# Will this change to a Trainium2 kernel pass its check?

The kernel runs 3 model parts in a row (pe, gru, lumina) on the 8 cores of one Trainium2 chip. It is written with Tile and Bass and kept as a source tree under src/, which a build step joins into one file. The check builds it, runs it in the instruction-level simulator with the race detector on, and compares the outputs with a reference. The source before the change passes.

## The change

~~~diff
--- a/src/common/norm.py
+++ b/src/common/norm.py
@@ -12,13 +12,15 @@
     k.act.after(k.act, m)
     m = k.act.mark(nc.scalar.activation(out=rstd, in_=ln, func=ACT.Exp, scale=-0.5))
     return m
-def feature_norm(k, x, x_mark, parts, c, sq, ln, rstd, chunks, n, width, eps, banks, out, gain, bias, free=None):
+def feature_norm(k, x, x_mark, parts, c, sq, ln, rstd, chunks, n, width, eps, banks, out, gain, bias, idle=None):
     nc, sb = k.nc, k.sb
     total = sums(k, parts, banks[0], n)
     mean = sb.bank(banks[0])[:, 0:n].unsqueeze(1).broadcast_to([P, chunks, n])
     k.dve.after(k.pe, total)
     k.dve.after(k.dve, x_mark)
     centred = k.dve.mark(nc.vector.scalar_tensor_tensor(out=c, in0=mean, scalar=-1.0 / width, in1=x, op0=ALU.mult, op1=ALU.add))
+    if idle:
+        idle(0)
     k.act.after(k.dve, centred)
     half = chunks // 2
     squares = []
@@ -26,13 +28,13 @@
         m = k.act.mark(nc.scalar.activation(out=sq[:, a:b], in_=c[:, a:b], func=ACT.Square))
         squares += [(sq[:, i], k.act, m) for i in range(a, b)]
     total = sums(k, squares, banks[1], n)
+    if idle:
+        idle(1)
     m = root(k, banks[1], n, total, width, eps, ln, rstd)
     k.dve.after(k.act, m)
     k.dve.after(k.dve, centred)
     m = k.dve.mark(nc.vector.tensor_mul(c, c, rstd.unsqueeze(1).broadcast_to([P, chunks, n])))
     k.dve.after(k.dve, m)
-    if free:
-        k.dve.after(*free)
     for i in range(chunks):
         inst = nc.vector.tensor_scalar(out=out[:, i], in0=c[:, i], scalar1=gain(i), scalar2=bias(i), op0=ALU.mult, op1=ALU.add)
     return k.dve.mark(inst)
--- a/src/common/vectors.py
+++ b/src/common/vectors.py
@@ -46,16 +46,13 @@
         at = COL[name][0]
         for i, src in enumerate((a, b)):
             batch.load(engine, k.sb.v_rows[at : at + 1, 64 * i : 64 * i + 64], ins[src][:].rearrange("(r p) -> r p", r=1))
-def turn(k, batch, bank, free):
+def turn(k, batch, bank):
     nc, sb = k.nc, k.sb
     n = N_ALL
     ps = sb.bank_bf(bank)[:, 0:n]
     batch.done(k.pe)
-    k.pe.after(*free)
-    m = k.pe.mark(nc.tensor.transpose(ps, sb.v_rows[0:n, :], sb.k_ident[0:n, 0:n]))
-    k.dve.after(k.pe, m)
-    m = k.dve.mark(nc.vector.tensor_copy(sb.v_cols[:, 0:n], ps))
-    k.dve.after(k.dve, m)
-    nc.vector.tensor_mul(sb.v_bols[:, :], col(k, "pe_b_o", 0, 8), col(k, "pe_ls_a", 0, 8))
-    return k.dve.mark(nc.vector.tensor_mul(sb.v_bdls[:, :], col(k, "pe_b_down", 0, 8), col(k, "pe_ls_m", 0, 8)))
+    k.act.after(k.pe, k.pe.mark(nc.tensor.transpose(ps, sb.v_rows[0:n, :], sb.k_ident[0:n, 0:n])))
+    k.pool.after(k.act, k.act.mark(nc.scalar.copy(sb.v_cols[:, 0:n], ps)))
+    nc.gpsimd.tensor_mul(sb.v_bols[:, :], col(k, "pe_b_o", 0, 8), col(k, "pe_ls_a", 0, 8))
+    return k.pool.chain(nc.gpsimd.tensor_mul(sb.v_bdls[:, :], col(k, "pe_b_down", 0, 8), col(k, "pe_ls_m", 0, 8)))
 
--- a/src/lumina/enter.py
+++ b/src/lumina/enter.py
@@ -12,7 +12,7 @@
     copier.after(k.pe, k.pe.mark(inst))
     copy = k.nc.scalar.copy if copier is k.act else k.nc.vector.tensor_copy
     return copier.mark(copy(out.rearrange("p c t -> p (c t)"), ps))
-def norm_and_send(k, g, rows_mark):
+def norm_and_send(k, g, rows_mark, behind):
     nc, sb = k.nc, k.sb
     y = sb.g_y1[0:32, 1]
     k.dve.after(k.act, rows_mark)
@@ -31,7 +31,7 @@
     k.pe.after(k.dve, g.tails[6])
     x = turn(k, y, (k.act, rows_mark), BANK_X, sb.l_xT[:, :, :], k.act)
     k.pool.after(k.dve, turn(k, sb.l_n[0:32, :], (k.dve, n), BANK_N, sb.l_nT[:, :, :], k.dve))
-    k.x.gather("nall", sb.l_nall[:, :, :, :].rearrange("p r c t -> p r (c t)"), sb.l_nT[:, :, :].rearrange("p c t -> p (c t)"), (k.pool, "mod"))
+    k.x.gather("nall", sb.l_nall[:, :, :, :].rearrange("p r c t -> p r (c t)"), sb.l_nT[:, :, :].rearrange("p c t -> p (c t)"), (k.pool, behind))
     return x
 def load_angles(k):
     batch = Batch(k.tc, "l_angles")
--- a/src/lumina/layer.py
+++ b/src/lumina/layer.py
@@ -4,23 +4,17 @@
     for key, out, in_ in load.projection_weights(k):
         k.stream.push(key, out, in_, [(k.pe, k.up_done[7])])
 def prefetch_late(k):
-    for key, out, in_ in (*load.mod_weights(k), *load.mlp_weights(k)):
+    for key, out, in_ in load.mlp_weights(k):
         k.stream.push(key, out, in_, [(k.pe, k.down_done)])
 class Beside:
     def __init__(self, k):
-        self.k, self.mark = k, None
-        self.silu = mod.condition(k)
-        self.batch, self.angles = enter.load_angles(k), None
-    def part(self, first, count):
-        self.mark = mod.columns(self.k, self.silu, first, count)
-        if first + count == 9:
-            mod.send(self.k, self.mark)
+        self.k, self.batch, self.angles = k, enter.load_angles(k), None
     def turn_angles(self, first):
         self.angles = enter.tables(self.k, self.batch, first)
         self.k.pe.after(self.k.act, self.angles)
     def calls(self, first):
         free = []
-        return [lambda: free.extend(first()), lambda: self.turn_angles(free)] + [lambda i=i: self.part(3 * i, 3) for i in range(3)]
+        return [lambda: free.extend(first()), lambda: self.turn_angles(free)]
 def heads(k, early, angles, x, y1):
     sb = k.sb
     y1.send(k, 0, 64, sb.g_y1[0:64, 0], (k.act, early()))
--- a/src/lumina/load.py
+++ b/src/lumina/load.py
@@ -9,8 +9,9 @@
     loads.append(("l_w_o1", sb.l_w_o[0:64, 1], ins["lumina_w_o"][128:192, :]))
     return loads
 def mod_weights(k):
-    src = rows(k, "lumina_w_mod")
-    return [(f"l_mod{i}", k.sb.l_w_mod[:, :, 384 * i : 384 * i + 384], src[:, :, 384 * i : 384 * i + 384]) for i in range(3)]
+    sb, src = k.sb, rows(k, "lumina_w_mod")
+    parts = ((sb.l_w_mod1, 768, 256), (sb.l_w_mod0, 0, 768), (sb.l_w_mod2, 1024, 128))
+    return [(f"l_mod{i}", dst[:, :, :], src[:, :, at : at + n]) for i, (dst, at, n) in enumerate(parts)]
 def mlp_weights(k):
     sb = k.sb
     return [(n, dst, rows(k, src)) for n, dst, src in (
--- a/src/lumina/mod.py
+++ b/src/lumina/mod.py
@@ -1,25 +1,30 @@
 from src.common import vectors
-from src.common.names import ACT, ALU, P
+from src.common.names import ACT, P
 from src.lumina.config import GAIN_A, GAIN_M, KC
 BANK = 7
 def vector(k, which, c=0, count=1):
     at = KC * which + c
     return k.sb.l_mod[:, :, :].rearrange("p r j -> p (r j)")[:, at : at + count]
-def condition(k):
+def condition(k, cols):
     nc, sb = k.nc, k.sb
     cond = vectors.col(k, "lumina_cond", 0, KC)
-    k.dve.after(k.act, k.act.mark(nc.scalar.activation(out=sb.l_th[:, :], in_=cond, func=ACT.Tanh, scale=0.5)))
-    k.dve.chain(nc.vector.scalar_tensor_tensor(out=sb.l_th[:, :], in0=sb.l_th[:, :], scalar=1.0, in1=cond, op0=ALU.add, op1=ALU.mult))
-    return k.dve.mark(nc.vector.tensor_scalar_mul(sb.l_silu[:, :], sb.l_th[:, :], 0.5))
+    k.act.after(*cols)
+    k.pool.after(*cols)
+    k.pool.after(k.act, k.act.mark(nc.scalar.activation(out=sb.l_th[:, :], in_=cond, func=ACT.Tanh, scale=0.5)))
+    k.pool.chain(nc.gpsimd.tensor_mul(sb.l_c0[:, :], sb.l_th[:, :], cond))
+    k.pool.chain(nc.gpsimd.tensor_add(sb.l_c0[:, :], sb.l_c0[:, :], cond))
+    return k.pool.mark(nc.gpsimd.tensor_scalar_mul(sb.l_silu[:, :], sb.l_c0[:, :], 0.5))
+def chunk(k, j, silu):
+    nc, sb = k.nc, k.sb
+    w, key, at = (sb.l_w_mod0, "l_mod1", j) if j < 6 else (sb.l_w_mod1, "l_mod0", j - 6) if j < 8 else (sb.l_w_mod2, "l_mod2", 0)
+    k.pe.after(k.pool, silu)
+    k.stream.wait(k.pe, key)
+    for c in range(KC):
+        inst = nc.tensor.matmul(sb.bank(BANK)[:, j : j + 1], lhsT=w[:, c, at * P : (at + 1) * P], rhs=sb.l_silu[:, c : c + 1], start=(c == 0), stop=(c == KC - 1))
+    return inst
 def columns(k, silu, first, count):
-    nc, sb = k.nc, k.sb
-    ps = sb.bank(BANK)
-    k.pe.after(k.dve, silu)
     for j in range(first, first + count):
-        if j % 3 == 0:
-            k.stream.wait(k.pe, f"l_mod{j // 3}")
-        for c in range(KC):
-            inst = nc.tensor.matmul(ps[:, j : j + 1], lhsT=sb.l_w_mod[:, c, j * P : (j + 1) * P], rhs=sb.l_silu[:, c : c + 1], start=(c == 0), stop=(c == KC - 1))
+        inst = chunk(k, j, silu)
     return k.pe.mark(inst)
 def send(k, mark):
     nc, sb = k.nc, k.sb
--- a/src/lumina/plan.py
+++ b/src/lumina/plan.py
@@ -6,16 +6,19 @@
 ROWS = (
     ("l_w_qkv", W0, (P, 12, 576), BF, "down", "l_qkv"),
     ("l_w_o", W0 + 13824, (P, 2, 1536), BF, "down", "l_wo"),
-    ("l_w_mod", W0 + 19968, (P, 12, 1152), BF, "gru", "gru"),
+    ("l_w_mod0", A0 + 29184, (P, 12, 768), BF, "wo", "wo"),
+    ("l_w_mod1", 4096, (P, 12, 256), BF, "att", "wo"),
+    ("l_w_mod2", A0 + 20736, (P, 12, 128), BF, "wo", "wo"),
     ("l_w_gate", W0 + 47616, (P, 12, 512), BF, "gru", "l_ff"),
     ("l_w_up", W0 + 59904, (P, 12, 512), BF, "gru", "l_ff"),
     ("l_w_down", W0 + 72192, (P, 4, 1536), BF, "gru", "l_down"),
-    ("l_silu", 3264, (P, 12), BF, "start", "gru"),
+    ("l_silu", 3264, (P, 12), BF, "start", "wo"),
     ("l_modown", 3296, (P, 9), F32, "start", "gru"),
     ("l_mod", 3360, (P, 8, 9), F32, "start", "end"),
     ("l_g1", 3648, (P, 12), F32, "start", "end"),
     ("l_g2", 3712, (P, 12), F32, "start", "end"),
     ("l_th", 3776, (P, 12), F32, "start", "gru"),
+    ("l_c0", 3872, (P, 12), F32, "start", "gru"),
     ("l_n", L0, (P, 768), BF, "l_in", "l_in"),
     ("l_nT", L0 + 1536, (P, 6, 32), BF, "l_in", "l_in"),
     ("l_nall", L0 + 2304, (P, 8, 6, 32), BF, "gru_out", "l_in"),
--- a/src/pe/first.py
+++ b/src/pe/first.py
@@ -43,6 +43,6 @@
         if i is not None:
             marks[i] = project.products(k, p, i, CHUNKS[i], [(k.act, n.copied[t - 1]), (k.dve, scaled)])
             project.raw(k, p, i, CHUNKS[i][3], marks[i])
-    k.norms, p.blank = n, blank(k)
+    k.norms, p.blank, p.last = n, blank(k), marks[2][2]
     return p
 
--- a/src/pe/layer.py
+++ b/src/pe/layer.py
@@ -1,8 +1,11 @@
 from src.common import consts, tables, vectors
 from src.common.lines import Batch
+from src.common.warm import warm
 from src.gru import layer as gru_layer
 from src.lumina import layer as lumina_layer
-from src.pe import attention, first, load, mlp, output
+from src.lumina import load as lumina_load
+from src.lumina import mod
+from src.pe import attention, first, load, mlp, output, project
 from src.pe.config import TILES
 class Loads:
     def __init__(self, k):
@@ -31,10 +34,22 @@
     load.own_rows(k, loads.own)
     for key, out, in_ in load.down_weights(k)[4:]:
         k.stream.push(key, out, in_, [(k.dve, k.norms.rows[TILES - 1])])
+    for key, out, in_ in lumina_load.mod_weights(k)[:1]:
+        k.stream.push(key, out, in_, [(k.pe, projected.last)])
+    k.cols = vectors.turn(k, loads.late, project.BANK_SPARE)
+    silu = mod.condition(k, (k.pool, k.cols))
     s = attention.run(k, projected)
-    cols = vectors.turn(k, loads.late, 0, s.max_ring.read[s.max_ring.count - 2])
     x_mark = output.own_transposed(k, loads.own, (2, 3), (s.max_ring.read[s.max_ring.count - 1],) * 2)
-    h2 = output.run(k, x_mark, s)
+    for key, out, in_ in lumina_load.mod_weights(k)[1:]:
+        k.stream.push(key, out, in_, [(k.dve, x_mark)])
+    def idle(i):
+        if i == 0:
+            k.pe.after(k.dve, s.divided[2, 1])
+            k.mod = mod.columns(k, silu, 0, 9)
+        else:
+            warm(k, 6, 8)
+            mod.send(k, k.mod)
+    h2 = output.run(k, x_mark, s, idle)
     tables.use(k, tables.GELU)
     act, x2_mark = mlp.up(k, h2)
     tables.use(k, tables.GATES)
--- a/src/pe/output.py
+++ b/src/pe/output.py
@@ -16,10 +16,11 @@
         k.dve.after(k.pe, k.pe.mark(inst))
         mark = k.dve.mark(nc.vector.tensor_copy(sb.pe_xT[:, 4 * half : 4 * half + 4], ps))
     return mark
-def run(k, x_mark, attention):
+def run(k, x_mark, attention, idle):
     nc, sb = k.nc, k.sb
     bias = sb.v_bols[:, :].unsqueeze(2).broadcast_to([P, KC, OWN])
     k.dve.after(k.dve, x_mark)
+    k.dve.after(k.pool, k.cols)
     for h in range(2):
         k.dve.after(k.pe, attention.weighed[2, 9, h])
     added = k.dve.mark(nc.vector.tensor_tensor(out=sb.pe_x2[:, :, :], in0=sb.pe_xT[:, :, :], in1=bias, op=ALU.add))
@@ -44,6 +45,6 @@
     k.wo_done = k.pe.n
     return norm.feature_norm(
         k, sb.pe_x2[:, :, :], read[KC - 1], parts, sb.pe_c[:, :, :], sb.pe_sq[:, :, :], sb.pe_rstd[:, 1], sb.pe_rstd[:, 0], KC, OWN, WIDTH,
-        sb.k_eps[:, 0:1], BANKS_NORM, sb.pe_h2[:, :, :], lambda i: vectors.col(k, "pe_g_m", i), lambda i: vectors.col(k, "pe_b_m", i),
+        sb.k_eps[:, 0:1], BANKS_NORM, sb.pe_h2[:, :, :], lambda i: vectors.col(k, "pe_g_m", i), lambda i: vectors.col(k, "pe_b_m", i), idle,
     )
 
--- a/src/schedule.py
+++ b/src/schedule.py
@@ -18,7 +18,7 @@
             y0.send(k, 128, 32, sb.pe_y0n[0:32, 1], (k.dve, narrow))
             return (k.act, wide), (k.dve, narrow)
         g, late, early = gru.run(k, entry, beside.calls(rows_of_y0))
-        x = enter.norm_and_send(k, g, late)
+        x = enter.norm_and_send(k, g, late, y0.pieces[-1])
         y1.send(k, 64, 32, sb.g_y1[0:32, 1], (k.act, late))
         y0.arrived(k, k.sp)
     y0.store(k, k.outs[0], 10, 0)
~~~

## Review

The diff places l_w_mod0, l_w_mod1 and l_w_mod2 in src/lumina/plan.py at A0 + 29184, 4096 and A0 + 20736, alive from phases "wo" and "att". Which tiles and phases of src/pe/plan.py hold those bytes?

~~~text
$ cat -n src/pe/plan.py | sed -n '1,75p'
1	from src.common.names import BF, F32, P
2	W_QKV, W_O, W_UP, W_DN, A0 = 4096, 10240, 26624, 92160, 157696
3	X_TILES = W_DN + 45056
4	DN_HEAD = 16
5	ROWS = (
6	    ("w_qkv", W_QKV, (P, 3, 8, P), BF, "start", "qkv"),
7	    ("w_o", W_O, (P, 8, 1024), BF, "start", "wo"),
8	    ("w_up", W_UP, (P, 8, 8, 512), BF, "start", "up"),
9	    ("w_dn", W_DN, (P, DN_HEAD, 1024), BF, "start", "down"),
10	    ("w_dn_tail", W_DN + DN_HEAD * 2048, (P, 32 - DN_HEAD, 1024), BF, "att", "down"),
11	    ("pe_x", X_TILES, (P, 10, 1024), BF, "start", "qkv"),
12	    ("pe_hT", A0, (P, 8, 1280), BF, "start", "qkv"),
13	    ("pe_hn", W_DN + 32768, (P, 4, 1024), BF, "start", "qkv"),
14	    ("pe_qb", A0 + 24576, (P, 2, 512), BF, "start", "qkv"),
15	    ("pe_t1", A0 + 26624, (P, 2, 512), BF, "start", "qkv"),
16	    ("pe_t2", W_DN + 40960, (P, 2, 512), BF, "start", "qkv"),
17	    ("pe_cvb", A0 + 28672, (P, P), F32, "start", "qkv"),
18	    ("pe_qa", A0 + 29184, (P, 2, 1280), BF, "start", "att"),
19	    ("pe_ka", A0 + 34304, (P, 2, 1280), BF, "start", "att"),
20	    ("pe_va", A0 + 39424, (P, 10, 256), BF, "start", "att"),
21	    ("pe_cosT", A0 + 44544, (P, 1280), BF, "start", "qkv"),
22	    ("pe_sinT", A0 + 47104, (P, 1280), BF, "start", "qkv"),
23	    ("pe_mixall", A0 + 49664, (P, 8, 160), BF, "start", "wo"),
24	    ("v_bqkv", A0 + 53504, (1, 3, P), BF, "start", "qkv"),
25	    ("pe_angn", A0 + 52224, (P, 2, 10, 32), BF, "start", "qkv"),
26	    ("pe_angx", W_DN + 43008, (P, 8, 2, 32, 2), BF, "start", "qkv"),
27	    ("pe_PT0", A0, (P, 10, 512), BF, "att", "att"),
28	    ("pe_PT1", A0 + 10240, (P, 10, 512), BF, "att", "att"),
29	    ("pe_m2", A0 + 20480, (P, 2, 8, 2), F32, "att", "att"),
30	    ("pe_m1", A0 + 20608, (P, 2, 8), F32, "att", "att"),
31	    ("pe_ln", A0 + 20672, (P, 512), F32, "att", "att"),
32	    ("pe_rl", A0 + 22720, (P, 512), F32, "att", "att"),
33	    ("pe_mix", A0 + 24768, (P, 8, 160), BF, "att", "wo"),
34	    ("pe_xo", A0 + 44544, (P, 2, 1024), BF, "att", "att"),
35	    ("pe_xT", A0 + 52224, (P, 8, 160), BF, "att", "wo"),
36	    ("pe_x2", A0, (P, 8, 160), F32, "wo", "down"),
37	    ("pe_x2b", A0 + 5120, (P, 8, 160), BF, "wo", "wo"),
38	    ("pe_c", A0 + 7680, (P, 8, 160), F32, "wo", "wo"),
39	    ("pe_sq", A0 + 12800, (P, 8, 160), BF, "wo", "wo"),
40	    ("pe_h2", A0 + 15360, (P, 8, 160), BF, "wo", "up"),
41	    ("pe_rstd", A0 + 17920, (P, 2, 160), F32, "wo", "wo"),
42	    ("pe_hid", A0 + 29184, (P, 32, 160), BF, "up", "down"),
43	    ("pe_y0", A0 + 19200, (P, 8, 160), BF, "down", "gru_out"),
44	    ("pe_y0n", A0 + 21760, (P, 2, 1024), BF, "down", "gru"),
45	)
~~~

The plan shows l_w_mod1 (12*256*2 = 6144 bytes at 4096) on w_qkv's bytes, l_w_mod0 on pe_qa, pe_ka, pe_va and pe_xo, and l_w_mod2 on pe_ln and pe_rl. Open hazards: those overwrites, the stream's counts, a block on the loading queue, DVE or PE order at idle, and v_cols readers. How does src/pe/layer.py order pushes?

~~~text
$ cat -n src/pe/layer.py | sed -n '1,60p'
1	from src.common import consts, tables, vectors
2	from src.common.lines import Batch
3	from src.gru import layer as gru_layer
4	from src.lumina import layer as lumina_layer
5	from src.pe import attention, first, load, mlp, output
6	from src.pe.config import TILES
7	class Loads:
8	    def __init__(self, k):
9	        tc = k.tc
10	        self.early, self.late, self.consts, self.qkv = (Batch(tc, n) for n in ("early", "late", "consts", "qkv"))
11	        self.angles, self.own = Batch(tc, "angles"), Batch(tc, "own")
12	        self.x = [Batch(tc, f"x{t}") for t in range(TILES)]
13	def start(k):
14	    loads = Loads(k)
15	    load.x_tiles(k, loads.x)
16	    consts.load(k, loads.consts)
17	    load.projection_weights(k, loads.qkv)
18	    vectors.load_early(k, loads.early)
19	    load.angles(k, loads.angles)
20	    vectors.load_late(k, loads.late)
21	    return loads
22	def run(k):
23	    nc, sb = k.nc, k.sb
24	    loads = start(k)
25	    loads.x[TILES - 1].done(k.sp)
26	    for key, out, in_ in (*load.output_weights(k), *load.up_weights(k), *load.down_weights(k)[:4]):
27	        k.stream.push(key, out, in_)
28	    projected = first.run(k, loads)
29	    for which in range(2):
30	        k.sp.after(projected.turns[2, which].adder, projected.turns[2, which].done)
31	    load.own_rows(k, loads.own)
32	    for key, out, in_ in load.down_weights(k)[4:]:
33	        k.stream.push(key, out, in_, [(k.dve, k.norms.rows[TILES - 1])])
34	    s = attention.run(k, projected)
35	    cols = vectors.turn(k, loads.late, 0, s.max_ring.read[s.max_ring.count - 2])
36	    x_mark = output.own_transposed(k, loads.own, (2, 3), (s.max_ring.read[s.max_ring.count - 1],) * 2)
37	    h2 = output.run(k, x_mark, s)
38	    tables.use(k, tables.GELU)
39	    act, x2_mark = mlp.up(k, h2)
40	    tables.use(k, tables.GATES)
41	    for line in (k.act, k.dve):
42	        k.x.departed(line, k.x.sent)
43	    gru_layer.prefetch(k)
44	    lumina_layer.prefetch_early(k)
45	    entry = gru_layer.Entry(k, gru_layer.small_loads(k, [(k.pe, k.wo_done)]))
46	    return mlp.down(k, act, x2_mark, entry.chunk), entry
~~~

The diff pushes the three mod loads through k.stream and waits on them by key in mod.chunk. How does k.stream issue a push, which semaphore counts it, and can another load satisfy its wait? The path is guessed from the name k.stream and from src/common/lines.py, whose import stands in the diff's context.

~~~text
$ cat -n src/common/stream.py | sed -n '1,60p'
1	LANES = 6
2	class Stream:
3	    def __init__(self, tc, sp):
4	        self.sp = sp
5	        self.sems = [tc.alloc_semaphore(f"stream_{i}") for i in range(LANES)]
6	        self.count = 0
7	        self.at = {}
8	    def push(self, key, out, in_, free=()):
9	        i, lane = self.count, self.count % LANES
10	        if i >= LANES:
11	            self.sp.e.wait_ge(self.sems[lane], 16 * (i // LANES))
12	        for line, mark in free:
13	            self.sp.after(line, mark)
14	        self.sp.e.dma_start(out=out, in_=in_).then_inc(self.sems[lane], 16)
15	        self.at[key] = i
16	        self.count += 1
17	    def wait(self, line, key):
18	        i = self.at[key]
19	        lane, value = i % LANES, 16 * (i // LANES + 1)
20	        name = f"stream_{lane}"
21	        if line.seen.get(name, 0) < value:
22	            line.e.wait_ge(self.sems[lane], value)
23	            line.seen[name] = value
~~~

stream.py shows a push waits for the previous load of its lane and that keys name the count, so the swapped keys l_mod0 and l_mod1 match mod.chunk. The l_w_mod1 load overwrites w_qkv after projected.last. In src/pe/first.py, is marks[2][2] behind the last reader of w_qkv?

~~~text
$ cat -n src/pe/first.py | sed -n '1,50p'
1	from src.common import rope
2	from src.pe import norm, project
3	from src.pe.config import CHUNKS, TILES, columns
4	LAST = {3: 0, 7: 1, 9: 2}
5	IDLE = {1: 3, 2: 3, 3: 3, 6: 2, 7: 3, 9: 2}
6	def blank(k):
7	    nc, sb = k.nc, k.sb
8	    k.pool.chain(nc.gpsimd.memset(sb.pe_va[:, :, 64:192], 1.0))
9	    k.pool.chain(nc.gpsimd.memset(sb.pe_qa[64:128, :, :], 0.0))
10	    return k.pool.chain(nc.gpsimd.memset(sb.pe_ka[64:128, :, :], 1.0))
11	def run(k, loads):
12	    sb = k.sb
13	    n, p = norm.Norm(), project.Chunks()
14	    loads.consts.done(k.pe)
15	    jobs = [(sb.pe_angn[:, i, c[0] : c[0] + c[1]], columns(out, c)) for c in CHUNKS for i, out in enumerate((sb.pe_cosT, sb.pe_sinT))]
16	    tables = rope.Tables(sb.pe_angx, (4, 5))
17	    norm.stats(k, n, 0, loads.x[0])
18	    norm.rows(k, n, 0)
19	    norm.stats(k, n, 1, loads.x[1])
20	    norm.rows(k, n, 1)
21	    norm.scale(k, n, 0)
22	    norm.turn(k, n, 0, (0, 1), project.BANK_SPARE, 10)
23	    marks = {}
24	    for t in range(2, TILES + 4):
25	        if t < TILES:
26	            norm.stats(k, n, t, loads.x[t])
27	            norm.rows(k, n, t)
28	        if t - 1 < TILES:
29	            norm.scale(k, n, t - 1)
30	            norm.turn(k, n, t - 1, (0, 1), project.BANK_SPARE, IDLE.get(t - 1, 0))
31	        if t == 3:
32	            scaled, bias = project.fold(k, loads.qkv, loads.early)
33	            loads.angles.done(k.pool)
34	        if 3 <= t < 6:
35	            tables.add(k, *jobs[2 * t - 6])
36	            tables.add(k, *jobs[2 * t - 5])
37	        i = LAST.get(t - 3)
38	        if i is not None:
39	            k.pe.after(k.act, tables.copied[5])
40	            project.turn(k, p, i, CHUNKS[i], tables.copied[5], k.dve if i == 2 else k.pool)
41	            project.values(k, p, i, CHUNKS[i], marks[i][2], bias)
42	        i = LAST.get(t - 1)
43	        if i is not None:
44	            marks[i] = project.products(k, p, i, CHUNKS[i], [(k.act, n.copied[t - 1]), (k.dve, scaled)])
45	            project.raw(k, p, i, CHUNKS[i][3], marks[i])
46	    k.norms, p.blank = n, blank(k)
47	    return p
~~~

This opens the other side of project.products, called in the first.py hunk, and project.BANK_SPARE, which the diff gives to vectors.turn. Which instructions read w_qkv, what do the marks cover, and what is BANK_SPARE?

~~~text
$ cat -n src/pe/project.py | sed -n '1,80p'
1	from src.common import rope
2	from src.common.names import ACT, ALU, P
3	from src.pe.config import CHUNKS, KC
4	BANK_Q, BANK_K, BANKS_TURN, BANK_V, BANK_SPARE = 2, 3, (4, 5), 6, 7
5	def fold(k, weights, early):
6	    nc, sb = k.nc, k.sb
7	    weights.done(k.pe)
8	    early.done(k.pe)
9	    ps, pv = sb.bank(BANK_Q), sb.bank(BANK_K)[:, 0:P]
10	    for i in range(2):
11	        for c in range(KC):
12	            nc.tensor.matmul(ps[:, i : i + 1], lhsT=sb.w_qkv[:, i, c], rhs=sb.v_ba[:, c : c + 1], start=(c == 0), stop=False)
13	        inst = nc.tensor.matmul(ps[:, i : i + 1], lhsT=sb.v_bqkv[:, i], rhs=sb.k_ones[0:1, 0:1], start=False, stop=True)
14	    qk = k.pe.mark(inst)
15	    for c in range(KC):
16	        nc.tensor.matmul(pv, lhsT=sb.v_ba[:, c : c + 1].broadcast_to([P, P]), rhs=sb.w_qkv[:, 2, c], start=(c == 0), stop=False)
17	    v = k.pe.mark(nc.tensor.matmul(pv, lhsT=sb.k_ones[0:1, :], rhs=sb.v_bqkv[:, 2], start=False, stop=True))
18	    early.done(k.dve)
19	    gains = k.dve.mark(nc.vector.tensor_copy(sb.v_gaf[:, :], sb.v_ga[:, :]))
20	    k.dve.after(k.pe, qk)
21	    nc.vector.tensor_copy(sb.v_cqk[:, :], ps[:, 0:2])
22	    k.act.after(k.pe, v)
23	    bias = k.act.mark(nc.scalar.copy(sb.pe_cvb[:, :], pv))
24	    k.dve.after(k.pe, v)
25	    k.dve.after(k.dve, gains)
26	    for c in range(KC):
27	        inst = nc.vector.tensor_scalar_mul(sb.w_qkv[:, :, c], sb.w_qkv[:, :, c], sb.v_gaf[:, c : c + 1])
28	    return k.dve.mark(inst), bias
29	class Chunks:
30	    def __init__(self):
31	        self.raw, self.turns, self.values = {}, {}, {}
32	def products(k, s, i, chunk, ready):
33	    nc, sb = k.nc, k.sb
34	    _, _, t0, n, _, _ = chunk
35	    for line, mark in ready:
36	        k.pe.after(line, mark)
37	    marks = []
38	    for which, bank in enumerate((BANK_Q, BANK_K)):
39	        ps = sb.bank(bank)[:, 0:n]
40	        k.pe.after(k.act, s.raw.get((i - 1, which)))
41	        for c in range(KC):
42	            inst = nc.tensor.matmul(ps, lhsT=sb.w_qkv[:, which, c], rhs=sb.pe_hT[:, c, t0 : t0 + n], start=(c == 0), stop=(c == KC - 1))
43	        marks.append(k.pe.mark(inst))
44	    ps = sb.bank(BANK_V)[:, 0:n]
45	    k.pe.after(k.dve, s.values.get(i - 1))
46	    for t in range(n // P):
47	        for c in range(KC):
48	            at = t0 + t * P
49	            inst = nc.tensor.matmul(ps[:, t * P : (t + 1) * P], lhsT=sb.pe_hT[:, c, at : at + P], rhs=sb.w_qkv[:, 2, c], start=(c == 0), stop=(c == KC - 1))
50	    marks.append(k.pe.mark(inst))
51	    return marks
52	def raw(k, s, i, n, marks):
53	    for which, bank in enumerate((BANK_Q, BANK_K)):
54	        k.act.after(k.pe, marks[which])
55	        before = s.turns.get((i - 1, which))
56	        if before:
57	            k.act.after(k.pool, before.cos)
58	        s.raw[i, which] = k.act.mark(
59	            k.nc.scalar.activation(out=k.sb.pe_qb[:, which, 0:n], in_=k.sb.bank(bank)[:, 0:n], func=ACT.Identity, bias=k.sb.v_cqk[:, which : which + 1], scale=1.0)
60	        )
61	def turn(k, s, i, chunk, tables, adder):
62	    sb = k.sb
63	    _, _, t0, n, _, _ = chunk
64	    cols = slice(t0, t0 + n)
65	    k.pool.after(k.act, tables)
66	    k.dve.after(k.act, tables)
67	    for which, dst in enumerate((sb.pe_qa, sb.pe_ka)):
68	        outs = [(slice(0, 64), dst[0:64, 0, cols]), (slice(64, 128), dst[0:64, 1, cols])]
69	        before = s.turns.get((i - 1, which))
70	        s.turns[i, which] = rope.rotate(
71	            k, sb.pe_qb[:, which, 0:n], (k.act, s.raw[i, which]), n, sb.pe_cosT[:, cols], sb.pe_sinT[:, cols], BANKS_TURN[which],
72	            (k.dve, before.sin if before else None), sb.pe_t1[:, which, 0:n], sb.pe_t2[:, which, 0:n], before, outs, adder,
73	        )
74	def values(k, s, i, chunk, mark, bias):
75	    nc, sb = k.nc, k.sb
76	    _, _, t0, n, _, _ = chunk
77	    ps = sb.bank(BANK_V)[:, 0:n].rearrange("p (t f) -> p t f", f=P)
78	    a, tiles = t0 // P, n // P
79	    k.dve.after(k.pe, mark)
80	    k.dve.after(k.act, bias)
~~~

The diff loads l_w_mod0 and l_w_mod2 after x_mark and runs the mod columns after divided[2, 1]. In src/pe/attention.py, where are pe_qa, pe_ka, pe_va, pe_ln and pe_rl last read, in which engine order, and which banks are used after the new vectors.turn?

~~~text
$ cat -n src/pe/attention.py | sed -n '1,80p'
1	from src.common import softmax, tables
2	from src.common.names import AXIS, P
3	from src.pe.config import CHUNKS, SCALE, TILES
4	PIECES = ((0, 640), (640, 640))
5	BANKS_MAX, BANKS_SCORE, BANKS_OUT = (0, 2), (4, 5), (6, 7)
6	class State:
7	    def __init__(self):
8	        self.max_ring, self.score_ring = softmax.Pass(BANKS_MAX), softmax.Pass(BANKS_SCORE)
9	        self.rows, self.max_done, self.weighed, self.divided = {}, {}, {}, {}
10	def max_units(k, s, j):
11	    sb, nc = k.sb, k.nc
12	    _, _, t0, n, _, _ = CHUNKS[j]
13	    tiles = n // P
14	    def unit(h, t, i):
15	        q = sb.pe_qa[:, h, t0 + t * P : t0 + (t + 1) * P]
16	        k0, width = PIECES[i]
17	        softmax.max_unit(k, s.max_ring, q, sb.pe_ka[:, h], k0, width, sb.pe_m2[:, j % 2, h * 4 + t, i : i + 1])
18	    def finish():
19	        k.dve.after(*s.max_ring.read[s.max_ring.count - 1])
20	        for h in range(2):
21	            m = sb.pe_m1[:, j % 2, 4 * h : 4 * h + tiles]
22	            mark = k.dve.mark(nc.vector.reduce_max(out=m, in_=sb.pe_m2[:, j % 2, 4 * h : 4 * h + tiles], axis=AXIS.X))
23	            s.rows[j, h] = softmax.max_rows(k, m, mark, tiles, s.max_ring, sb.pe_qa[64:65, h, t0 : t0 + n])
24	    units = [lambda h=h, t=t, i=i: unit(h, t, i) for h in range(2) for t in range(tiles) for i in range(2)]
25	    return units + [finish]
26	def weigh(k, s, j, beside):
27	    sb, nc = k.sb, k.nc
28	    _, _, t0, n, each, own = CHUNKS[j]
29	    probs = (sb.pe_PT0, sb.pe_PT1)
30	    units = [(t, h) for t in range(TILES) for h in range(2)]
31	    scored, beside = {}, list(beside)
32	    for i in range(len(units) + 2):
33	        if i < len(units):
34	            t, h = units[i]
35	            k.pe.after(k.act, s.rows[j, h])
36	            free = (k.pe, s.weighed.get((j - 1, t, h)))
37	            scored[i] = softmax.score_unit(k, s.score_ring, sb.pe_qa[:, h, t0 : t0 + n], sb.pe_ka[:, h, t * P : (t + 1) * P], n, SCALE, probs[h][:, t, 0:n], free)
38	        if beside:
39	            beside.pop(0)()
40	        if i >= 2:
41	            t, h = units[i - 2]
42	            if t == 0:
43	                k.pe.after(k.dve, s.divided.get((j - 1, h)))
44	            s.weighed[j, t, h] = softmax.value_unit(k, sb.bank(BANKS_OUT[h])[:, 0:n], sb.pe_va[:, t, h * P : h * P + P], probs[h][:, t, 0:n], scored[i - 2], t == 0, t == TILES - 1)
45	    for rest in beside:
46	        rest()
47	    last = TILES - 1
48	    outs = [(BANKS_OUT[h], s.weighed[j, last, h], h == 1) for h in range(2)]
49	    inverse = softmax.inverse_sums(k, outs, n, sb.pe_ln, sb.pe_rl, (k.dve, s.divided.get((j - 1, 1))))
50	    k.dve.after(k.act, inverse)
51	    for h in range(2):
52	        mine = slice(64 * h, 64 * h + 64)
53	        k.dve.after(k.pe, s.weighed[j, last, h])
54	        src = sb.bank(BANKS_OUT[h])[mine, 0:n].rearrange("p (c w) -> p c w", w=each)
55	        rec = sb.pe_rl[mine, 0:n].rearrange("p (c w) -> p c w", w=each)
56	        s.divided[j, h] = k.dve.mark(nc.vector.tensor_mul(sb.pe_mix[mine, :, own : own + each], src, rec))
57	    k.pool.after(k.dve, s.divided[j, 1])
58	    k.x.scatter(f"mix{j}", sb.pe_mixall[:, :, own : own + each], sb.pe_mix[:, :, own : own + each])
59	def run(k, p):
60	    s = State()
61	    last = len(CHUNKS) - 1
62	    for i in range(len(CHUNKS)):
63	        for which in range(2):
64	            k.pe.after(p.turns[i, which].adder, p.turns[i, which].done)
65	    k.pe.after(k.dve, p.values[last])
66	    k.pe.after(k.pool, p.blank)
67	    tables.use(k, tables.ATTENTION)
68	    for unit in max_units(k, s, 0):
69	        unit()
70	    for j in range(len(CHUNKS)):
71	        weigh(k, s, j, max_units(k, s, j + 1) if j + 1 < len(CHUNKS) else ())
72	    return s
~~~

The diff passes idle and x_mark into src/pe/output.py. Where do own_transposed and run read pe_xo and pe_xT, which engine orders lie between x_mark and the attention readers, and which banks do they hold?

~~~text
$ cat -n src/pe/output.py | sed -n '1,50p'
1	from src.common import norm, vectors
2	from src.common.names import ALU, P
3	from src.pe.config import EPS, KC, OWN, WIDTH
4	BANKS = (0, 1, 2, 3)
5	BANKS_NORM = (4, 5)
6	def own_transposed(k, batch, banks, free):
7	    nc, sb = k.nc, k.sb
8	    batch.done(k.pe)
9	    for half in range(2):
10	        ps = sb.bank_bf(banks[half])[:, 0 : 4 * OWN].rearrange("p (k t) -> p k t", k=4)
11	        k.pe.after(*free[half])
12	        for i in range(4):
13	            c = 4 * half + i
14	            nc.tensor.transpose(ps[:, i, 0:P], sb.pe_xo[:, 0, c * P : (c + 1) * P], sb.k_ident[:, :])
15	            inst = nc.tensor.transpose(ps[:, i, P:OWN], sb.pe_xo[0:32, 1, c * P : (c + 1) * P], sb.k_ident[0:32, 0:32])
16	        k.dve.after(k.pe, k.pe.mark(inst))
17	        mark = k.dve.mark(nc.vector.tensor_copy(sb.pe_xT[:, 4 * half : 4 * half + 4], ps))
18	    return mark
19	def run(k, x_mark, attention):
20	    nc, sb = k.nc, k.sb
21	    bias = sb.v_bols[:, :].unsqueeze(2).broadcast_to([P, KC, OWN])
22	    k.dve.after(k.dve, x_mark)
23	    for h in range(2):
24	        k.dve.after(k.pe, attention.weighed[2, 9, h])
25	    added = k.dve.mark(nc.vector.tensor_tensor(out=sb.pe_x2[:, :, :], in0=sb.pe_xT[:, :, :], in1=bias, op=ALU.add))
26	    for j in range(3):
27	        k.x.arrived(k.pe, f"mix{j}")
28	    for i in range(2):
29	        k.stream.wait(k.pe, f"w_o{i}")
30	    k.pe.after(k.dve, x_mark)
31	    read, parts = {}, []
32	    for m in range(KC):
33	        ps = sb.bank(BANKS[m % 4])[:, 0:OWN]
34	        k.pe.after(k.dve, read.get(m - 4))
35	        for r in range(KC):
36	            inst = nc.tensor.matmul(ps, lhsT=sb.w_o[:, r, m * P : (m + 1) * P], rhs=sb.pe_mixall[:, r], start=(r == 0), stop=(r == KC - 1))
37	        k.dve.after(k.pe, k.pe.mark(inst))
38	        k.dve.after(k.dve, added)
39	        read[m] = k.dve.mark(
40	            nc.vector.scalar_tensor_tensor(out=sb.pe_x2[:, m], in0=ps, scalar=vectors.col(k, "pe_ls_a", m), in1=sb.pe_x2[:, m], op0=ALU.mult, op1=ALU.add)
41	        )
42	        k.act.after(k.dve, read[m])
43	        parts.append((sb.pe_x2b[:, m], k.act, k.act.mark(nc.scalar.copy(sb.pe_x2b[:, m], sb.pe_x2[:, m]))))
44	    k.wo_done = k.pe.n
45	    return norm.feature_norm(
46	        k, sb.pe_x2[:, :, :], read[KC - 1], parts, sb.pe_c[:, :, :], sb.pe_sq[:, :, :], sb.pe_rstd[:, 1], sb.pe_rstd[:, 0], KC, OWN, WIDTH,
47	        sb.k_eps[:, 0:1], BANKS_NORM, sb.pe_h2[:, :, :], lambda i: vectors.col(k, "pe_g_m", i), lambda i: vectors.col(k, "pe_b_m", i),
48	    )
~~~

first.py and project.py show marks[2][2] behind the last w_qkv reader; output.py shows x_mark behind the pe_xo transposes and attention's PE and DVE work. But k.wo_done is taken before idle emits the mod columns. What do plans in src/gru place over l_w_mod1?

~~~text
$ grep -rnE 'wo_done|def warm|W_QKV|^    \("[a-z]_[a-z0-9_]+",|k\.mod\b|^[A-Z]0.* = [0-9]|G0|BANK_*S? ?=|BANKS?_[A-Z]+ ?=|BANKS? ?=|y0\.pieces|\.pieces' src/gru
src/gru/state.py:3:BANK_A, BANK_B = 5, 6
src/gru/plan.py:3:W0 = 4096
src/gru/plan.py:4:G0 = A0 + 29184 + 10240
src/gru/plan.py:6:    ("g_w_in", W0, (P, 6, 2304), BF, "down", "gru"),
src/gru/plan.py:7:    ("g_w_back", W0 + 27648, (P, 6, 2304), BF, "down", "gru"),
src/gru/plan.py:8:    ("g_w_o", W0 + 55296, (P, 6, 768), BF, "down", "gru_out"),
src/gru/plan.py:9:    ("g_h", G0, (P, 2, 192), F32, "down", "gru"),
src/gru/plan.py:10:    ("g_hb", G0 + 1536, (P, 192), BF, "down", "gru"),
src/gru/plan.py:11:    ("g_hT", G0 + 1920, (P, 6, 7, 32), BF, "down", "gru_out"),
src/gru/plan.py:12:    ("g_xT", G0 + 4608, (P, 6, 6, 32), BF, "down", "gru_out"),
src/gru/plan.py:13:    ("g_b_in", G0 + 6912, (1, 2304), BF, "down", "gru"),
src/gru/plan.py:14:    ("g_b_o", G0 + 11520, (1, 768), BF, "down", "gru_out"),
src/gru/plan.py:15:    ("g_r", A0 + 25856, (P, 192), F32, "gru", "gru"),
src/gru/plan.py:16:    ("g_z", A0 + 26624, (P, 192), F32, "gru", "gru"),
src/gru/plan.py:17:    ("g_xn", A0 + 34688, (P, 2, 192), F32, "gru", "gru"),
src/gru/plan.py:18:    ("g_u", A0 + 28160, (P, 192), F32, "gru", "gru"),
src/gru/plan.py:19:    ("g_t", A0 + 28928, (P, 192), F32, "gru", "gru"),
src/gru/plan.py:20:    ("g_n", A0 + 29696, (P, 192), F32, "gru", "gru"),
src/gru/plan.py:22:    ("g_y1", A0 + 30464, (P, 2, 768), BF, "gru", "l_in"),
src/gru/steps.py:4:BANKS_A, BANKS_B = (0, 1), (2, 3)
~~~

gru/plan.py places g_w_in at 4096 on l_w_mod1, and g_b_in at A0 + 29184 + 10240 + 6912 = A0 + 46336, below the end A0 + 29184 + 12*768*2 = A0 + 47616 of l_w_mod0. Both rows begin at "down". Which waits do prefetch and small_loads in src/gru/layer.py give these loads?

~~~text
$ grep -rnE 'def |free|push|load\(|after\(|small_loads|up_done|g_w_in|g_b_in|memset|start\(|\.e\.' src/gru/layer.py
5:def prefetch(k):
6:    up = k.up_done
9:            k.stream.push(key, out, in_, [(k.pe, mark)])
10:def small_loads(k, free):
12:    for line, mark in free:
13:        k.pool.after(line, mark)
17:    def __init__(self, k, small):
19:    def chunk(self, c, mark):
25:def run(k, entry, between=()):
~~~

This follows k.wo_done from the last lines of output.py: it closes before idle(0) emits the mod columns. Where in all of src/ are wo_done and up_done set and waited on, and where are warm, arrived, departed and k.x.sent defined?

~~~text
$ grep -rnE 'wo_done|up_done|def (warm|after|mark|chain|arrived|departed|gather|scatter|value_unit)|\.sent\b|"mod"|pieces|BANK_*S? ?=|BANKS ?=|BANK ?=' src
src/main.py:19:        self.up_done = {}
src/pe/output.py:4:BANKS = (0, 1, 2, 3)
src/pe/output.py:44:    k.wo_done = k.pe.n
src/pe/layer.py:42:        k.x.departed(line, k.x.sent)
src/pe/layer.py:45:    entry = gru_layer.Entry(k, gru_layer.small_loads(k, [(k.pe, k.wo_done)]))
src/pe/mlp.py:6:BANKS = (0, 1, 2, 3, 6, 7, 4, 5)
src/pe/mlp.py:22:            k.up_done[j // 4] = k.pe.n
src/gru/layer.py:6:    up = k.up_done
src/schedule.py:32:        k.x.departed(k.pool, k.x.sent)
src/common/warm.py:1:def warm(k, bank, count):
src/common/arena.py:3:BANK = 512
src/common/lines.py:7:    def mark(self, inst):
src/common/lines.py:11:    def chain(self, inst):
src/common/lines.py:15:    def after(self, line, value):
src/common/results.py:4:        self.name, self.pieces = name, []
src/common/results.py:10:        self.pieces.append(key)
src/common/results.py:11:    def arrived(self, k, line):
src/common/results.py:12:        for key in self.pieces:
src/common/exchange.py:4:        self.left, self.sent = tc.alloc_semaphore("exchange_left"), 0
src/common/exchange.py:11:        self.sent += self.nc.gpsimd.remote_dma_broadcast_local_sem_inc
src/common/exchange.py:13:        return self.sent
src/common/exchange.py:14:    def gather(self, key, dst, src, behind=None):
src/common/exchange.py:16:    def scatter(self, key, dst, src, behind=None):
src/common/exchange.py:18:    def arrived(self, line, key):
src/common/exchange.py:23:    def departed(self, line, sent):
src/common/softmax.py:41:def value_unit(k, out, values, probs, probs_mark, first, last):
src/lumina/layer.py:5:        k.stream.push(key, out, in_, [(k.pe, k.up_done[7])])
src/lumina/layer.py:34:    return mlp.run(k, x2, k.x.sent)
src/lumina/mod.py:4:BANK = 7
src/lumina/mod.py:28:    k.x.gather("mod", sb.l_mod[:, :, :], sb.l_modown[:, :])
src/lumina/mod.py:31:    k.x.arrived(k.dve, "mod")
src/lumina/enter.py:34:    k.x.gather("nall", sb.l_nall[:, :, :, :].rearrange("p r c t -> p r (c t)"), sb.l_nT[:, :, :].rearrange("p c t -> p (c t)"), (k.pool, "mod"))
~~~

src/pe/mlp.py lists bank 7 in up, and src/gru/layer.py gives prefetch marks from up_done and makes pool wait in small_loads. Still open: who reads bank 7 in mod.send, whether pool waits for it, and what the nall gather now waits for. What are the send and the behind wait?

~~~text
$ grep -rnE '(^|, )L0.* =|l_modown|k\.(act|pool|dve)\.after\(k\.pe, mark\)|behind|arrived\(|gather\(|wait_ge|\.send\(|remote_dma|tc\.alloc_semaphore|matmul\(.*(BANK|bank\(bank)|trigger|"g_y0|w_out' src
src/pe/output.py:27:        k.x.arrived(k.pe, f"mix{j}")
src/pe/project.py:79:    k.dve.after(k.pe, mark)
src/gru/steps.py:34:    k.act.after(k.pe, mark)
src/schedule.py:17:            y0.send(k, 0, 128, sb.pe_y0n[:, 0], (k.act, wide))
src/schedule.py:18:            y0.send(k, 128, 32, sb.pe_y0n[0:32, 1], (k.dve, narrow))
src/schedule.py:22:        y1.send(k, 64, 32, sb.g_y1[0:32, 1], (k.act, late))
src/schedule.py:23:        y0.arrived(k, k.sp)
src/schedule.py:27:        y1.arrived(k, k.sp)
src/schedule.py:31:        y2.send(k, 0, 32, sb.l_yn[:, :], (k.act, rows))
src/schedule.py:33:        y2.arrived(k, k.sp)
src/common/norm.py:10:    k.act.after(k.pe, mark)
src/common/warm.py:4:        k.nc.tensor.matmul(k.sb.bank(bank), lhsT=k.sb.k_ident[:, :], rhs=rhs, start=True, stop=True)
src/common/sections.py:6:    fin = k.tc.alloc_semaphore(f"fin_{name}")
src/common/lines.py:4:        self.sem = tc.alloc_semaphore(f"line_{name}")
src/common/lines.py:17:            self.e.wait_ge(line.sem, value)
src/common/lines.py:21:        self.name, self.sem, self.n = name, tc.alloc_semaphore(f"batch_{name}"), 0
src/common/lines.py:28:            line.e.wait_ge(self.sem, self.n)
src/common/stream.py:5:        self.sems = [tc.alloc_semaphore(f"stream_{i}") for i in range(LANES)]
src/common/stream.py:11:            self.sp.e.wait_ge(self.sems[lane], 16 * (i // LANES))
src/common/stream.py:22:            line.e.wait_ge(self.sems[lane], value)
src/common/results.py:9:        k.x.send(key, self.buf[:, at : at + n, :], src, repeat="R p f -> S R p f")
src/common/results.py:11:    def arrived(self, k, line):
src/common/results.py:13:            k.x.arrived(line, key)
src/common/exchange.py:4:        self.left, self.sent = tc.alloc_semaphore("exchange_left"), 0
src/common/exchange.py:6:    def send(self, key, dst, src, behind=None, **pattern):
src/common/exchange.py:7:        if behind:
src/common/exchange.py:8:            self.arrived(*behind)
src/common/exchange.py:9:        sem = self.tc.alloc_semaphore(f"came_{key}")
src/common/exchange.py:10:        self.nc.gpsimd.remote_dma_broadcast_einops(dst, src, sem, self.left, **pattern)
src/common/exchange.py:11:        self.sent += self.nc.gpsimd.remote_dma_broadcast_local_sem_inc
src/common/exchange.py:14:    def gather(self, key, dst, src, behind=None):
src/common/exchange.py:15:        return self.send(key, dst, src, behind, repeat="R p f -> S p R f")
src/common/exchange.py:16:    def scatter(self, key, dst, src, behind=None):
src/common/exchange.py:17:        return self.send(key, dst, src, behind, rearrange="R p S f -> S p R f")
src/common/exchange.py:18:    def arrived(self, line, key):
src/common/exchange.py:21:            line.e.wait_ge(sem, value)
src/common/exchange.py:25:            line.e.wait_ge(self.left, sent)
src/common/softmax.py:49:        k.act.after(k.pe, mark)
src/lumina/reduce.py:8:def exchange(k, key, spreads, behind):
src/lumina/reduce.py:11:    k.x.scatter(key, k.sb.l_recv[:, :, :], k.sb.l_send[:, :, :, :].rearrange("p s m t -> p s (m t)"), (k.pool, behind))
(55 lines in all)
~~~

Exchange.send makes pool wait for behind, then allocates one semaphore per key; that output did not show L0 or the engine that reads bank 7 in mod.send. The diff keeps send and reroutes nall behind y0. In src/lumina, where is l_nall, and which engine copies bank 7 to l_modown, with which waits?

~~~text
$ grep -rnE 'L0.* = |"l_nall"|"l_nT"|modown|bank\(BANK\)|k\.(act|dve|pool)\.after\(k\.(pe|dve|act), mark\)|^[A-Z0-9_, ]+ = |l_g[12]|prefetch' src/lumina
src/lumina/config.py:2:TOKENS, WIDTH, HIDDEN = 256, 1536, 4096
src/lumina/config.py:3:KC, XC = WIDTH // P, 6
src/lumina/config.py:4:HEADS, HEAD = 3, 64
src/lumina/config.py:5:TILES = TOKENS // P
src/lumina/config.py:6:OWN = 32
src/lumina/config.py:7:HC = HIDDEN // 8 // P
src/lumina/config.py:8:EPS = 1e-6
src/lumina/config.py:9:SCALE = 0.125
src/lumina/config.py:10:SHIFT_A, GAIN_A, GATE_A, SHIFT_M, GAIN_M, GATE_M = range(6)
src/lumina/output.py:5:BANKS, BANK_SUM, BANKS_NORM = (0, 1, 2, 6), 7, (3, 4)
src/lumina/output.py:26:    k.dve.after(k.pe, mark)
src/lumina/output.py:36:        KC, OWN, WIDTH, sb.k_eps[:, 1:2], BANKS_NORM, sb.l_h2[:, :, :], lambda i: sb.l_g2[:, i : i + 1], lambda i: mod.vector(k, SHIFT_M, i),
src/lumina/layer.py:3:def prefetch_early(k):
src/lumina/layer.py:6:def prefetch_late(k):
src/lumina/mlp.py:4:BANKS_GATE, BANKS_UP, BANKS_DOWN, BANK_SUM, BANK_ROWS = (0, 2), (1, 6), (3, 4, 5, 7), 0, 1
src/lumina/mlp.py:42:    k.dve.after(k.pe, mark)
src/lumina/project.py:4:BANKS_MEAN, BANKS_V = (3, 4, 5), (6, 7)
src/lumina/project.py:5:LOADS = (("l_qkv0",), ("l_qkv1",), ("l_qkv2", "l_qkv3"))
src/lumina/plan.py:3:W0 = 68608
src/lumina/plan.py:4:V0 = 4096
src/lumina/plan.py:5:L0, L1 = A0, A0 + 29184 + 18048
src/lumina/plan.py:6:ROWS = (
src/lumina/plan.py:14:    ("l_modown", 3296, (P, 9), F32, "start", "gru"),
src/lumina/plan.py:16:    ("l_g1", 3648, (P, 12), F32, "start", "end"),
src/lumina/plan.py:17:    ("l_g2", 3712, (P, 12), F32, "start", "end"),
src/lumina/plan.py:20:    ("l_nT", L0 + 1536, (P, 6, 32), BF, "l_in", "l_in"),
src/lumina/plan.py:21:    ("l_nall", L0 + 2304, (P, 8, 6, 32), BF, "gru_out", "l_in"),
src/lumina/plan.py:57:HEADS_USE = (
src/lumina/plan.py:58:    "k_mats", "k_eps", "k_minus", "v_cols", "pe_y0", "g_w_o", "g_hC", "g_b_o", "g_y1", "l_mod", "l_g1", "l_g2", "l_nall", "l_hT", "l_cosT", "l_sinT",
src/lumina/plan.py:62:TAIL_USE = (
src/lumina/plan.py:63:    "k_mats", "k_eps", "l_mod", "l_g2", "l_recv", "l_x2", "l_xT", "l_x2b", "l_c", "l_sq2", "l_rstd", "l_h2", "l_h2all", "l_w_gate", "l_w_up",
src/lumina/mod.py:4:BANK = 7
src/lumina/mod.py:16:    ps = sb.bank(BANK)
src/lumina/mod.py:26:    k.dve.after(k.pe, mark)
src/lumina/mod.py:27:    k.pool.after(k.dve, k.dve.mark(nc.vector.tensor_add(sb.l_modown[:, :], sb.bank(BANK)[:, 0:9], vectors.col(k, "lumina_b_mod", 0, 9))))
src/lumina/mod.py:28:    k.x.gather("mod", sb.l_mod[:, :, :], sb.l_modown[:, :])
src/lumina/mod.py:32:    nc.vector.tensor_scalar_add(sb.l_g1[:, :], vector(k, GAIN_A, 0, KC), 1.0)
src/lumina/mod.py:33:    return k.dve.mark(nc.vector.tensor_scalar_add(sb.l_g2[:, :], vector(k, GAIN_M, 0, KC), 1.0))
src/lumina/enter.py:6:BANK_X, BANK_N, BANKS_ANGLES = 5, 6, (4, 7)
src/lumina/enter.py:63:        marks.append(k.dve.mark(nc.vector.tensor_scalar(out=dst, in0=src, scalar1=sb.l_g1[:, c : c + 1], scalar2=mod.vector(k, SHIFT_A, c), op0=ALU.mult, op1=ALU.add)))
(41 lines in all)
~~~

DVE adds the lumina_b_mod columns to bank 7 into l_modown after the PE mark (src/lumina/mod.py:26-27), pool waits for DVE and gathers, and l_nall lies at A0 + 2304. Not opened: the full plan rows near l_c0 and v_bols, the tail of the lumina feature_norm call, and g_hC's place. Those stay open and weigh lightly. Does the changed kernel pass?

## Verdict

1. The change turns v_rows before attention and moves the mod weights, columns and send into the pe phase. 2. l_w_mod1 covers w_qkv exactly; its push waits for marks[2][2], behind the last w_qkv matmul (project.py:49-50). 3. l_w_mod0 and l_w_mod2 replace pe_qa, pe_ka, pe_va, pe_xo, pe_ln and pe_rl. Their push waits for x_mark, behind the transposes, attention's PE work and divided on DVE (attention.py:56, output.py:14-17). 4. Keys match their tiles; stream.py:10-19 orders each lane. 5. Bank 7: ACT's copy in turn precedes rows[0, h], which PE awaits before the first values; divided[2, 1] guards the columns; DVE's mod.py:27 read stands before the h2 mark. 6. Weightiest: g_b_in begins at A0 + 46336, under l_w_mod0's end A0 + 47616, and small_loads waits for wo_done, taken before the columns. Pool already waits in mod.send for DVE, hence for PE, before small_loads: closed. g_w_in takes its mark from up_done, later than the columns. 7. nall lands at A0 + 2304 on pe_x2; a peer's last y0 piece follows its wide and narrow marks, which likely come after pe_x2's last read. That, the neighbours of l_c0 and v_bols, g_hC, and any free argument in the lumina norm call were not read and stay open; none seems likely to fire. The kernel likely passes.

Forecast: passes.

## The check

~~~text
tile_stack_pe_gru_lumina.py: 44 modules, 1663 lines
Relative error of output 0 in the simulator: 2.944e-03
Relative error of output 1 in the simulator: 3.911e-03
Relative error of output 2 in the simulator: 4.379e-03
1 passed
~~~

## What the pass rests on

The changed kernel passed. The wait on x_mark in src/pe/layer.py keeps the loads of l_w_mod0 and l_w_mod2 behind attention. Taking only that wait away tests whether safety rests on it. What does the check report without it?

The wait on x_mark holds the loads of l_w_mod0 (A0 + 29184 to A0 + 47616) and l_w_mod2 (A0 + 20736 to A0 + 23808) until the pe_xo transposes and, by PE and DVE order, attention's reads of pe_qa, pe_ka, pe_va, pe_ln and pe_rl are done. Without it the loading queue has waited for projected.last, the marks of the projection's norms and turns, and earlier loads, but for no mark of attention, so the load can write pe_qa, pe_ka and pe_va while attention on PE still reads them.

~~~diff
--- a/src/pe/layer.py
+++ b/src/pe/layer.py
@@ -41,7 +41,7 @@
     s = attention.run(k, projected)
     x_mark = output.own_transposed(k, loads.own, (2, 3), (s.max_ring.read[s.max_ring.count - 1],) * 2)
     for key, out, in_ in lumina_load.mod_weights(k)[1:]:
-        k.stream.push(key, out, in_, [(k.dve, x_mark)])
+        k.stream.push(key, out, in_)
     def idle(i):
         if i == 0:
             k.pe.after(k.dve, s.divided[2, 1])
~~~

The check should fail in the simulator, likely with a data race (RaceCondition) between the l_w_mod0 load and accesses to pe_qa, pe_ka or pe_va; a read of conflicting bytes is the second possibility.

~~~text
tile_stack_pe_gru_lumina.py: 44 modules, 1663 lines
E   concourse.bass_interp.WorkerRaceCondition: Worker process crashed during simulation: 1 (exit code 1), 2 (exit code 1), 3 (exit code 1), 4 (exit code 1), 5 (exit code 1), 6 (exit code 1), 7 (exit code 1), 8 (exit code 1)
E   Worker 1 raised bass_rust.RaceCondition: Single-core race (core 0)
E   WRITE(timed_kernel/l_w_mod0_174) without proper synchronization with prior op READ(timed_kernel/pe_ka_129) which is PE instruction #410, but this WRITE is only synchronized with PE instructions through #287. The current op is SDMA packets on HWDGE queue of SP (qSPDynamicHW) engines 0,1,2,3,4,5,6,7,8,9,10,11,12,13,14,15 (#46 on engine 0).
E   Prior Instruction I-1225 :  PE Matmult out=[dt.float32@psum_banks_set:[[4096, 128], [1, 512]]] in=[dt.bfloat16@timed_kernel/pe_ka_129_set:[[2560, 128], [1, 512]], dt.bfloat16@timed_kernel/pe_qa_128_set+1024:[[2560, 128], [1, 128]]] start_tensor_calc=True stop_tensor_calc=True tile_size=(128, 128) tile_position=(0, 0)  layer=timed_kernel
E   Current Instruction I-1526 :  SP DMACopy wait:S[stream_1]>=48 out=[dt.bfloat16@timed_kernel/l_w_mod0_174_set:[[9216, 128], [768, 12], [1, 768]]] in=[dt.bfloat16@lumina_w_mod_set:[[1152, 128], [147456, 12], [1, 768]]] queue=qSPDynamicHW mode=Copy oob_is_err=True cce_op=AluOpType.bypass single_packet=False ant_dge_precooked=True  update:S[stream_1]+=16 layer=timed_kernel
E   Prior READ AP: PhysicalAccessPattern(ap=[[2560, 128], [1, 512]], offset=0, dtype=dt.bfloat16, dynamic_ap_info=None, memref='timed_kernel/pe_ka_129', memsetref='timed_kernel/pe_ka_129_set', shape_register=None, bass_ap=None)
E   Current WRITE AP: PhysicalAccessPattern(ap=[[9216, 128], [768, 12], [1, 768]], offset=0, dtype=dt.bfloat16, dynamic_ap_info=None, memref='timed_kernel/l_w_mod0_174', memsetref='timed_kernel/l_w_mod0_174_set', shape_register=None, bass_ap=None)
E   Shadow view of prior READ:465
E   Shadow view of current WRITE:633
E   Prior Instruction Traceback:
E     File "test_sim_stack_pe_gru_lumina.py", line 1161, in test_tile_stack_pe_gru_lumina
E       _rtest()
E     File "test_sim_stack_pe_gru_lumina.py", line 867, in test_tile_stack_pe_gru_lumina
E       _ret = tile_stack_pe_gru_lumina_kernel(tc, ins, outs)
E     File "src/main.py:35, in tile_stack_pe_gru_lumina_kernel
E       schedule__run(k)
E     File "src/schedule.py:12, in schedule__run
E       y, entry = pe_layer__run(k)
E     File "src/pe/layer.py:41, in pe_layer__run
E       s = pe_attention__run(k, projected)
E     File "src/pe/attention.py:71, in pe_attention__run
E       pe_attention__weigh(k, s, j, pe_attention__max_units(k, s, j + 1) if j + 1 < len(pe_config__CHUNKS) else ())
E     File "src/pe/attention.py:39, in pe_attention__weigh
E       beside.pop(0)()
E     File "src/pe/attention.py:24, in <lambda>
E       units = [lambda h=h, t=t, i=i: unit(h, t, i) for h in range(2) for t in range(tiles) for i in range(2)]
E     File "src/pe/attention.py:17, in unit
E       common_softmax__max_unit(k, s.max_ring, q, sb.pe_ka[:, h], k0, width, sb.pe_m2[:, j % 2, h * 4 + t, i : i + 1])
E     File "src/common/softmax.py:17, in common_softmax__max_unit
E       inst = nc.tensor.matmul(ps[:, at : at + m], lhsT=q, rhs=keys[:, k0 + at : k0 + at + m], start=True, stop=True)
E   Current Instruction Traceback:
E     File "test_sim_stack_pe_gru_lumina.py", line 1161, in test_tile_stack_pe_gru_lumina
E       _rtest()
E     File "test_sim_stack_pe_gru_lumina.py", line 867, in test_tile_stack_pe_gru_lumina
E       _ret = tile_stack_pe_gru_lumina_kernel(tc, ins, outs)
E     File "src/main.py:35, in tile_stack_pe_gru_lumina_kernel
E       schedule__run(k)
E     File "src/schedule.py:12, in schedule__run
E       y, entry = pe_layer__run(k)
E     File "src/pe/layer.py:44, in pe_layer__run
...
E     File "src/common/stream.py:14, in push
E       self.sp.e.dma_start(out=out, in_=in_).then_inc(self.sems[lane], 16)
E   caused by RuntimeError: in instruction I-1526: OpDebugInfo(OpDebugInfoData { op_name: None, tensorizer_id: None, filename: Some("tile_stack_pe_gru_lumina.py"), lineno: Some(117), bass_funcname: Some("common_stream__Stream.push"), kernel_name: Some("test_tile_stack_pe_gru_lumina:timed_kernel"), 
E   (The other workers' errors are in this exception's `raised`, and on stderr.)
1 failed
~~~

## Why

In src/pe/layer.py the pushes of l_w_mod0 and l_w_mod2 wait on the SP queue for x_mark, the DVE mark behind the pe_xo transposes. PE issues those transposes after attention.run, whose matmuls read pe_qa, pe_ka and pe_va in bytes that l_w_mod0 takes. With the wait the changed kernel passed. With it removed from both pushes, worker 1 raised RaceCondition: the l_w_mod0 write was synchronized with PE through #287, while a pe_ka read was PE #410. The runs do not isolate the guards of l_w_mod1, l_w_mod2, bank 7, g_b_in or nall. In these runs the reused bytes held when the load waited for a mark later than their reads and raced when l_w_mod0 lacked it; own_rows, before and after the change, likewise follows the waits on the last turns.

Read before the verdict: src/pe/plan.py:1-75, src/pe/layer.py:1-60, src/common/stream.py:1-60, src/pe/first.py:1-50, src/pe/project.py:1-80, src/pe/attention.py:1-80, src/pe/output.py:1-50.
